# Will this change to a Trainium2 kernel pass its check?

The kernel runs 3 model parts in a row (swinl, fnetl, tinyllama) on the 8 cores of one Trainium2 chip. It is written with Tile and Bass and kept as a source tree under src/, which a build step joins into one file. The check builds it, runs it in the instruction-level simulator with the race detector on, and compares the outputs with a reference. The source before the change passes.

## The change

~~~diff
--- a/src/schedule.py
+++ b/src/schedule.py
@@ -117,14 +117,14 @@
     fourier.channels(k, 2, 0, both)
     fourier.send(k, 2)
     fourier.positions(k, 0, 2, 2, k.dve)
-    fourier.channels(k, 0, 4, both)
-    fourier.send(k, 0)
+    for a in range(2):
+        fourier.channels(k, a, (4, 0)[a], both)
+        fourier.send(k, a)
     tokens.begin_first(k, 2, 6)
     tokens.add(k, "yf2", 2, 6)
-    tokens.first(k, (2,), (6,), (lambda: fourier.channels(k, 1, 0, (k.act, k.act)), lambda: begin_first_rest(k)))
+    tokens.first(k, (2,), (6,), (lambda: tokens.begin_first(k, 0, 2), lambda: tokens.begin_first(k, 1, 3)))
     k.stream.pieces(3, k.at["yf2"])
     tokens.send_transposed(k, "xT2", t["x1hi"][:, 2, :], 2, k.at["x1hi2"], 7, k.dve)
-    fourier.send(k, 1)
     tokens.low_part(k, 2)
     for a in range(2):
         warm(k, 2, 7, hot(k))
@@ -138,7 +138,7 @@
         tokens.send_transposed(k, f"xT{a}", t["x1hi"][:, a, :], a, k.at[f"x1hi{a}"], (7, 6)[a], k.dve)
     for a in range(2):
         tokens.low_part(k, a)
-    k.stream.pieces(1, k.at["red2_2"])
+    k.stream.pieces(2, k.at["red2_2_sent"])
     tokens.begin_second(k, 2, 6)
     for i in range(3):
         mlp.down(k, "d", i, (0, 4)[i % 2], (k.act, k.act))
@@ -154,9 +154,6 @@
     fnetl_mlp.up(k, 0, 2, (2, 3))
     inputs.transposed(k)
     inputs.scale(k, 6)
-def begin_first_rest(k):
-    for a in range(2):
-        tokens.begin_first(k, a, 2 + a)
 def last_part(k):
     down.second_half(k)
     k.rank, k.rank_act = k.nc.sync.partition_id(), k.nc.scalar.partition_id()
~~~

## Review

The change reorders the sends and channels of fourier in src/schedule.py, takes tokens.begin_first for blocks 0 and 1 out of begin_first_rest into the two entries of meanwhile, and changes k.stream.pieces(1, red2_2) to pieces(2, red2_2_sent). What order do lines 85 to 164 of src/schedule.py give to these calls before the change?

~~~text
$ cat -n src/schedule.py | sed -n '85,164p'
85	    ln_in.more_columns(k)
86	    mix.transpose(k, 1, 5)
87	    oproj.add(k, 0)
88	    mix.transpose(k, 2, 3)
89	    oproj.add(k, 1)
90	    oproj.residual(k)
91	    oproj.add(k, 2)
92	    warm(k, 4, 7, hot(k, "w_v"))
93	    ln_mid.normalize(k)
94	    ln_mid.transposed(k)
95	    ln_mid.send(k, "c")
96	    ln_mid.to_channels(k)
97	    warm(k, 14, 7, hot(k, "w_v"))
98	    ln_mid.send(k, "d", k.at["h2cg"])
99	    k.stream.pieces(2, k.at["h2cg"], k.at["x1_1"], *(k.at[f"mix_got{m}_sent"] for m in range(3)))
100	    k.pe.wait(k.at["w_up1"])
101	    warm(k, 8, 7, hot(k))
102	    mlp.up(k, "c", (4, 5, 6))
103	    mlp.down_channels(k, (0, 1, 7))
104	    fourier.begin(k)
105	    mlp.up(k, "d", (4, 5, 6))
106	    tables.transpose(k, (0, 1, 7))
107	    warm(k, 2, 0, hot(k))
108	def fnetl(k):
109	    t, both = k.t, (k.dve, k.act)
110	    k.stream.pieces(1, k.at["redc2"])
111	    for i in range(3):
112	        fourier.add(k, i)
113	    warm(k, 2, 0, hot(k))
114	    fourier.send_rows(k)
115	    fourier.positions(k, 2, 1, 7, k.dve)
116	    warm(k, 2, 0, hot(k))
117	    fourier.channels(k, 2, 0, both)
118	    fourier.send(k, 2)
119	    fourier.positions(k, 0, 2, 2, k.dve)
120	    fourier.channels(k, 0, 4, both)
121	    fourier.send(k, 0)
122	    tokens.begin_first(k, 2, 6)
123	    tokens.add(k, "yf2", 2, 6)
124	    tokens.first(k, (2,), (6,), (lambda: fourier.channels(k, 1, 0, (k.act, k.act)), lambda: begin_first_rest(k)))
125	    k.stream.pieces(3, k.at["yf2"])
126	    tokens.send_transposed(k, "xT2", t["x1hi"][:, 2, :], 2, k.at["x1hi2"], 7, k.dve)
127	    fourier.send(k, 1)
128	    tokens.low_part(k, 2)
129	    for a in range(2):
130	        warm(k, 2, 7, hot(k))
131	        tokens.add(k, f"yf{a}", a, 2 + a)
132	    warm(k, 1, 7, hot(k))
133	    k.stream.pieces(5, k.at["xT2"])
134	    tokens.first(k, (0, 1), (2, 3), (lambda: fnetl_mlp.up(k, 2, 3, (4, 5, 0, 1)), tokens.nothing))
135	    fnetl_mlp.down(k, 2, 2, 4, both)
136	    fnetl_mlp.send(k, 2)
137	    for a in range(2):
138	        tokens.send_transposed(k, f"xT{a}", t["x1hi"][:, a, :], a, k.at[f"x1hi{a}"], (7, 6)[a], k.dve)
139	    for a in range(2):
140	        tokens.low_part(k, a)
141	    k.stream.pieces(1, k.at["red2_2"])
142	    tokens.begin_second(k, 2, 6)
143	    for i in range(3):
144	        mlp.down(k, "d", i, (0, 4)[i % 2], (k.act, k.act))
145	    warm(k, 2, 7, hot(k))
146	    tokens.add(k, "red2_2", 2, 6)
147	    tokens.second(k, (2,), (6,), (lambda: warm(k, 2, 7, hot(k)), lambda: mlp.critical_rows(k, 2)))
148	    tokens.send_transposed(k, "z", t["y1o"][:, 2, :], 2, k.at["y1o2"], 7, k.dve)
149	    k.stream.until("w_dn3_3", k.at["z_sent"])
150	    for i in range(3):
151	        mlp.send(k, "d", i)
152	    ln_mid.send(k, "e")
153	    inputs.squares(k)
154	    fnetl_mlp.up(k, 0, 2, (2, 3))
155	    inputs.transposed(k)
156	    inputs.scale(k, 6)
157	def begin_first_rest(k):
158	    for a in range(2):
159	        tokens.begin_first(k, a, 2 + a)
160	def last_part(k):
161	    down.second_half(k)
162	    k.rank, k.rank_act = k.nc.sync.partition_id(), k.nc.scalar.partition_id()
163	def tinyllama(k):
164	    gate_up.matmuls(k, range(4))
~~~

Lines 108 to 159 of src/schedule.py gave the old order: channels for 1 ran on two act entries inside tokens.first at line 124, and send 1 followed send_transposed xT2. Where in src are the functions channels, positions, send, begin_first, first, pieces, until and low_part defined?

~~~text
$ grep -rnE 'def (channels|positions|send|begin_first|first|add|pieces|until|low_part|begin_second|second|send_transposed|warm|hot|begin|send_rows|down|up)\(' src
src/swinl/ln_mid.py:43:def send(k, batch, *after):
src/swinl/mlp.py:6:def up(k, batch, banks):
src/swinl/mlp.py:31:def down(k, batch, i, b0, lanes):
src/swinl/mlp.py:61:def send(k, batch, i, *after):
src/swinl/mlp.py:93:def send_rows(k, *after):
src/swinl/oproj.py:1:def begin(k):
src/swinl/oproj.py:7:def add(k, m):
src/schedule.py:32:def hot(k, name="w_up1"):
src/common/warm.py:1:def warm(k, n, bank, data, width=512):
src/common/stream.py:8:    def add(self, loads):
src/common/stream.py:18:    def until(self, last, *after):
src/common/stream.py:22:    def pieces(self, n, *after):
src/common/consts.py:19:def first(k):
src/common/exchange.py:4:    def send(self, name, dst, src, *after, **form):
src/fnetl/tokens.py:8:def begin_first(k, a, bank):
src/fnetl/tokens.py:15:def begin_second(k, a, bank):
src/fnetl/tokens.py:23:def add(k, name, a, bank):
src/fnetl/tokens.py:59:def first(k, blocks, banks, meanwhile=(nothing, nothing)):
src/fnetl/tokens.py:62:def second(k, blocks, banks, meanwhile=(nothing, nothing)):
src/fnetl/tokens.py:65:def low_part(k, a):
src/fnetl/tokens.py:70:def send_transposed(k, name, src, a, ready, bank, lane):
src/fnetl/tokens.py:80:def send_rows(k, a, *after):
src/fnetl/mlp.py:4:def up(k, lo, hi, banks):
src/fnetl/mlp.py:20:def down(k, a, lo, b0, lanes):
src/fnetl/mlp.py:37:def send(k, a, *after):
src/fnetl/loads.py:8:def channels(k, name, side, rank):
src/fnetl/fourier.py:7:def begin(k):
src/fnetl/fourier.py:14:def add(k, i):
src/fnetl/fourier.py:34:def send_rows(k):
src/fnetl/fourier.py:36:def positions(k, lo, n, bank, lane):
src/fnetl/fourier.py:48:def channels(k, a, b0, lanes):
src/fnetl/fourier.py:63:def send(k, a, *after):
~~~

The grep placed channels, positions and send in src/fnetl/fourier.py, begin_first, add and first in src/fnetl/tokens.py, and pieces in src/common/stream.py. Which tiles, banks and waits do the lines of src/fnetl/fourier.py give to positions, channels and send?

~~~text
$ cat -n src/fnetl/fourier.py | sed -n '1,75p'
1	import concourse.bass as bass
2	from src.common.lanes import copy
3	from src.fnetl.config import OWN
4	X = (2, 3)
5	def block(k, a):
6	    return k.arena.bank(X[a // 2])[:, 128 * (a % 2) : 128 * (a % 2) + 128]
7	def begin(k):
8	    nc, t = k.nc, k.t
9	    k.take(*X)
10	    k.pe.wait(k.at["x1o"], k.at["consts"])
11	    for a in range(3):
12	        for lo, hi in ((0, OWN), (OWN, 128)):
13	            nc.tensor.matmul(block(k, a)[:, lo:hi], lhsT=t["ident"][:], rhs=t["x1o"][:, a, : hi - lo], start=a % 2 == 0 and lo == 0, stop=False, skip_group_check=True)
14	def add(k, i):
15	    nc, t = k.nc, k.t
16	    k.pe.wait(k.at[f"redc{i}"])
17	    one = t["wsel"][:, 128:144]
18	    for j in (2 * i, 2 * i + 1):
19	        for a in range(3):
20	            out, sel = block(k, a)[:, 16 * j : 16 * j + 16], one
21	            if i == 0:
22	                out = bass.AP(out.tensor, out.offset, [out.ap[0], [OWN, 2], [1, 16]])
23	                sel = one.unsqueeze(1).to_broadcast([128, 2, 16])
24	            inst = nc.tensor.matmul(out, lhsT=t["redc"][:, j, 128 * a : 128 * a + 128], rhs=sel, start=False, stop=True, skip_group_check=True)
25	    if i == 2:
26	        m = k.pe.mark(inst)
27	        k.dve.wait(m)
28	        k.act.wait(m)
29	        first = copy(k, k.dve, t["xs"][:, 0:2, :].rearrange("p a c -> p (a c)"), k.arena.bank(X[0])[:, :256])
30	        second = copy(k, k.act, t["xs"][:, 2, :], block(k, 2))
31	        k.give([first], X[0])
32	        k.give([second], X[1])
33	        k.at["xs"] = [first, second]
34	def send_rows(k):
35	    k.exchange.send("xrow", k.t["xrow"][:], k.t["xs"][:], k.at["xs"], rearrange="R (S b) a c -> S b a R c")
36	def positions(k, lo, n, bank, lane):
37	    nc, t = k.nc, k.t
38	    k.take(bank)
39	    k.pe.wait(k.at["xs"], *(k.at[f"tT{a}"] for a in range(3)))
40	    c = slice(128 * lo, 128 * (lo + n))
41	    out = k.arena.bank(bank)[:, : 256 * n].rearrange("p (j c) -> p j c", j=2)
42	    for a in range(3):
43	        inst = nc.tensor.matmul(out, lhsT=t["xs"][:, a, :], rhs=t["tT"][:, a, :, c], start=a == 0, stop=a == 2)
44	    lane.wait(k.pe.mark(inst))
45	    m = copy(k, lane, t["pq"][:, :, c], out)
46	    k.give([m], bank)
47	    k.at.update({f"pq{a}": m for a in range(lo, lo + n)})
48	def channels(k, a, b0, lanes):
49	    nc, t = k.nc, k.t
50	    k.take(b0, b0 + 1)
51	    k.pe.wait(k.at["cos_d"], k.at["sin_d"], k.at[f"pq{a}"])
52	    for j in range(2):
53	        for n in range(2):
54	            inst = nc.tensor.matmul(k.arena.bank(b0 + n), lhsT=t["pq"][:, j, 128 * a : 128 * a + 128], rhs=t["cs"][:, j, 512 * n : 512 * n + 512], start=j == 0, stop=j == 1)
55	            if j:
56	                k.at[f"yf_mm{a}_{n}"] = k.pe.mark(inst)
57	    done = []
58	    for n, lane in enumerate(lanes):
59	        lane.wait(k.at[f"yf_mm{a}_{n}"], k.at["x1o_sent"])
60	        done.append(copy(k, lane, t["part2"][:, a, 512 * n : 512 * n + 512], k.arena.bank(b0 + n)))
61	        k.give([done[n]], b0 + n)
62	    k.at[f"yf_part{a}"] = done
63	def send(k, a, *after):
64	    t = k.t
65	    k.exchange.send(f"yf{a}", t["red2"][:, a, :], t["part2"][:, a, :], k.at[f"yf_part{a}"], *after, rearrange="R (S b) f -> S (R b) f")
~~~

The grep placed begin_first, add, first, low_part and send_transposed in src/fnetl/tokens.py. Which banks, start flags and waits do its lines give, and at which point do the two entries of meanwhile run?

~~~text
$ cat -n src/fnetl/tokens.py | sed -n '1,80p'
1	from src.common import norm
2	from src.common.lanes import copy
3	from src.common.types import BF16, OP
4	def window(k, h):
5	    return k.t["wsel"][:, 128 - 16 * h : 256 - 16 * h]
6	def eps(k, bank):
7	    k.nc.tensor.matmul(k.arena.bank(bank)[:, 128:130], lhsT=k.t["ones_f"][:], rhs=k.t["eps_row"][:, :2], start=False, stop=False, skip_group_check=True)
8	def begin_first(k, a, bank):
9	    nc, t = k.nc, k.t
10	    k.take(bank)
11	    k.pe.wait(k.at["xrow"], k.at["consts"], k.at["mean8"], k.at["eps_row"])
12	    x = t["xrow"][:, a].rearrange("b r (j c) -> b j r c", c=16)
13	    for h in range(8):
14	        nc.tensor.matmul(k.arena.bank(bank)[:, :128], lhsT=window(k, h)[:16], rhs=x[:, h], start=h == 0, stop=False, skip_group_check=True)
15	def begin_second(k, a, bank):
16	    nc, t = k.nc, k.t
17	    k.take(bank)
18	    k.pe.wait(k.at[f"x1hi{a}"], k.at[f"x1lo{a}"], k.at["rows2"])
19	    v = k.arena.bank(bank)[:, :128]
20	    nc.tensor.matmul(v, lhsT=t["blk8"][:], rhs=t["rows2"][:, 4, :], start=True, stop=False, skip_group_check=True)
21	    for name in ("x1hi", "x1lo"):
22	        nc.tensor.matmul(v, lhsT=t["ident"][:], rhs=t[name][:, a, :], start=False, stop=False, skip_group_check=True)
23	def add(k, name, a, bank):
24	    nc, t = k.nc, k.t
25	    eps(k, bank)
26	    k.pe.wait(k.at[name])
27	    for h in range(8):
28	        inst = nc.tensor.matmul(k.arena.bank(bank)[:, :128], lhsT=window(k, h), rhs=t["red2"][:, a, 128 * h : 128 * h + 128], start=False, stop=h == 7, skip_group_check=True)
29	    k.at[f"v_{name}"] = k.pe.mark(inst)
30	def normalize(k, tiles, meanwhile):
31	    nc, t = k.nc, k.t
32	    v = {a: k.arena.bank(bank) for _, a, bank, _, _ in tiles}
33	    mv = {a: t["mv3"][:, a, :] for a in v}
34	    ready, rstd, done = {}, {}, []
35	    for name, a, *_ in tiles:
36	        k.dve.wait(k.at[f"v_{name}"], k.at["gains"])
37	        k.dve.then(nc.vector.bn_stats(out=t["st3"][:, a, :], in_=v[a][:, :128]))
38	        k.dve.then(nc.vector.bn_aggr(out=mv[a][:, 0:2], in_=t["st3"][:, a, :]))
39	        ready[a] = k.dve.mark(nc.vector.scalar_tensor_tensor(out=mv[a][:, 1:2], in0=mv[a][:, 0:1], scalar=mv[a][:, 0:1], in1=mv[a][:, 1:2], op0=OP.mult, op1=OP.add))
40	    meanwhile[0]()
41	    for a in v:
42	        k.pe.wait(ready[a])
43	        ready[a] = k.pe.mark(nc.tensor.matmul(v[a][:, 128:130], lhsT=t["mean8"][:], rhs=mv[a][:, 0:2], start=False, stop=True, skip_group_check=True))
44	    meanwhile[1]()
45	    for a in v:
46	        k.dve.wait(ready[a])
47	        k.dve.then(nc.vector.tensor_copy(mv[a][:, 2:4], v[a][:, 128:130]))
48	        m = k.dve.mark(nc.vector.scalar_tensor_tensor(out=mv[a][:, 4:5], in0=mv[a][:, 2:3], scalar=mv[a][:, 2:3], in1=mv[a][:, 3:4], op0=OP.mult, op1=OP.subtract, reverse1=True))
49	        rstd[a] = norm.rsqrt(k, mv[a][:, 5:6], mv[a][:, 4:5], m)
50	    for _, a, bank, i, _ in tiles:
51	        m = k.dve.mark(nc.vector.scalar_tensor_tensor(out=t["t1"][:, a, :], in0=v[a][:, :128], scalar=mv[a][:, 2:3], in1=t["gains"][:, i, :], op0=OP.subtract, op1=OP.mult))
52	        k.give([m], bank)
53	    for _, a, _, i, out in tiles:
54	        k.dve.wait(m, rstd[a])
55	        done.append(k.dve.mark(nc.vector.scalar_tensor_tensor(out=out, in0=t["t1"][:, a, :], scalar=mv[a][:, 5:6], in1=t["gains"][:, i + 1, :], op0=OP.mult, op1=OP.add)))
56	    return done
57	def nothing():
58	    pass
59	def first(k, blocks, banks, meanwhile=(nothing, nothing)):
60	    done = normalize(k, [(f"yf{a}", a, bank, 0, k.t["x1hi"][:, a, :]) for a, bank in zip(blocks, banks)], meanwhile)
61	    k.at.update({f"x1hi{a}": m for a, m in zip(blocks, done)})
62	def second(k, blocks, banks, meanwhile=(nothing, nothing)):
63	    done = normalize(k, [(f"red2_{a}", a, bank, 2, k.t["y1o"][:, a, :]) for a, bank in zip(blocks, banks)], meanwhile)
64	    k.at.update({f"y1o{a}": m for a, m in zip(blocks, done)})
65	def low_part(k, a):
66	    nc, t = k.nc, k.t
67	    m = k.dve.mark(nc.vector.scalar_tensor_tensor(out=t["x1f"][:, a, :], in0=t["t1"][:, a, :], scalar=t["mv3"][:, a, 5:6], in1=t["gains"][:, 1, :], op0=OP.mult, op1=OP.add))
68	    k.dve.wait(m, k.at[f"x1hi{a}"])
69	    k.at[f"x1lo{a}"] = k.dve.mark(nc.vector.tensor_tensor(out=t["x1lo"][:, a, :], in0=t["x1f"][:, a, :], in1=t["x1hi"][:, a, :], op=OP.subtract))
70	def send_transposed(k, name, src, a, ready, bank, lane):
71	    nc, t = k.nc, k.t
72	    k.take(bank)
73	    k.pe.wait(ready)
74	    pt = k.arena.bank(bank, dtype=BF16)[:, :128]
75	    m = k.pe.mark(nc.tensor.transpose(pt, src, t["ident"][:]))
76	    lane.wait(m)
77	    done = copy(k, lane, t["xTo"][:, a, :], pt)
78	    k.give([done], bank)
79	    k.exchange.send(name, t["xT"][:, a], t["xTo"][:, a, :], done, repeat="R p f -> S p R f")
80	def send_rows(k, a, *after):
~~~

The grep placed pieces and until in src/common/stream.py. How does pieces order loads after the waits that it is given?

~~~text
$ cat -n src/common/stream.py | sed -n '1,60p'
1	RING = 3
2	HEAD = 13
3	PIECE = 4096
4	class Stream:
5	    def __init__(self, k):
6	        self.k, self.n, self.queue, self.begun = k, 0, [], []
7	        self.ring = [k.tc.alloc_semaphore(f"load_{i}") for i in range(RING + HEAD)]
8	    def add(self, loads):
9	        for name, dst, src in loads:
10	            rows = dst.shape[1] if len(dst.shape) == 3 else 1
11	            step = rows
12	            while step > 1 and 2 * step * dst.shape[-1] > PIECE:
13	                step = -(-step // 2)
14	            for lo in range(0, rows, step):
15	                hi = min(lo + step, rows)
16	                part = (dst, src) if rows == 1 else (dst[:, lo:hi, :], src[:, lo:hi, :])
17	                self.queue.append((name if hi == rows else None, *part))
18	    def until(self, last, *after):
19	        self.k.sp.wait(*after)
20	        while self.issue() != last:
21	            pass
22	    def pieces(self, n, *after):
23	        self.k.sp.wait(*after)
24	        for _ in range(n):
25	            self.issue()
26	    def issue(self):
27	        k = self.k
28	        name, dst, src = self.queue.pop(0)
29	        i, turn = (RING + self.n, 0) if self.n < HEAD else ((self.n - HEAD) % RING, (self.n - HEAD) // RING)
30	        self.n += 1
31	        if turn:
32	            k.sp.wait((self.ring[i], 16 * turn))
33	        k.nc.sync.dma_start(out=dst, in_=src).then_inc(self.ring[i], 16)
34	        self.begun.append((self.ring[i], 16 * (turn + 1)))
35	        if name:
36	            k.at[name], self.begun = self.begun, []
37	        return name
38	class Side:
39	    def __init__(self, k, lane, name):
40	        self.k, self.lane, self.name, self.n = k, lane, name, 0
41	    def load(self, parts, *after):
42	        sem = self.k.tc.alloc_semaphore(f"{self.name}_{self.n}")
43	        self.n += 1
44	        self.lane.wait(*after)
45	        for dst, src in parts:
46	            self.lane.e.dma_start(out=dst, in_=src).then_inc(sem, 16)
47	        return sem, 16 * len(parts)
~~~

src/common/stream.py line 23 makes sp wait for the given marks, then n queued loads start, so two loads now follow red2_2_sent. src/fnetl lines show channels guarded by take, marks and x1o_sent. What does src/common/exchange.py store under a name and under name_sent?

~~~text
$ cat -n src/common/exchange.py | sed -n '1,60p'
1	class Exchange:
2	    def __init__(self, k):
3	        self.k, self.n = k, 0
4	    def send(self, name, dst, src, *after, **form):
5	        k, tc = self.k, self.k.tc
6	        got, sent = tc.alloc_semaphore(f"got_{self.n}", fresh=True), tc.alloc_semaphore(f"sent_{self.n}")
7	        self.n += 1
8	        k.pool.wait(*after)
9	        i = k.nc.gpsimd.remote_dma_broadcast_einops(dst, src, remote_sem=got, local_sem=sent, **form)
10	        k.at[name] = got, i.ins.remote_sem_inc()
11	        k.at[name + "_sent"] = sent, k.nc.gpsimd.remote_dma_broadcast_local_sem_inc
12	        k.sent.append(k.at[name + "_sent"])
~~~

src/common/exchange.py gives name its own got semaphore with remote increments and name_sent the local send end. Which loads fill the stream queue in the lines before 85 of src/schedule.py?

~~~text
$ cat -n src/schedule.py | sed -n '1,80p'
1	from src import stores
2	from src.common import consts
3	from src.common.kernel import Kernel
4	from src.common.types import ACT
5	from src.common.warm import warm
6	from src.fnetl import config as fnetl_config
7	from src.fnetl import fourier
8	from src.fnetl import loads as fnetl_loads
9	from src.fnetl import mlp as fnetl_mlp
10	from src.fnetl import plan as fnetl_plan
11	from src.fnetl import tables, tokens
12	from src.swinl import attention, ln_in, ln_mid
13	from src.swinl import loads as swinl_loads
14	from src.swinl import mix, mlp, oproj
15	from src.swinl import plan as swinl_plan
16	from src.tinyllama import down, gate_up, inputs
17	from src.tinyllama import loads as tiny_loads
18	from src.tinyllama import plan as tiny_plan
19	def run(tc, ins, outs):
20	    k = Kernel(tc, ins)
21	    k.put_dram(swinl_plan.DRAM)
22	    for plan in (consts.PLAN, swinl_plan.PLAN, fnetl_plan.PLAN, tiny_plan.PLAN):
23	        k.put(plan)
24	    done = {}
25	    with tc.tile_critical(name="stack", done=done):
26	        start(k)
27	        swinl(k)
28	        fnetl(k)
29	        tinyllama(k)
30	        k.close(done, stores.arrivals(k))
31	    stores.run(k, outs)
32	def hot(k, name="w_up1"):
33	    return k.t[name][:].rearrange("p k c -> p (k c)")[:, :512]
34	def start(k):
35	    nc, t = k.nc, k.t
36	    for loads in (
37	        swinl_loads.stream(k),
38	        swinl_loads.stream_out(k),
39	        swinl_loads.stream_mlp(k),
40	        fnetl_loads.stream_tables(k),
41	        fnetl_loads.stream(k),
42	        tiny_loads.stream_gate_up(k),
43	        tiny_loads.stream_down(k),
44	    ):
45	        k.stream.add(loads)
46	    nc.scalar.preload_act_table(ACT.Exp)
47	    swinl_loads.small(k)
48	    k.stream.until("w_k1")
49	    swinl_loads.tables(k, k.sp_side, 1, 2)
50	    k.stream.until("w_o")
51	    swinl_loads.small_late(k)
52	    fnetl_loads.small(k)
53	    tiny_loads.small(k)
54	    consts.first(k)
55	    k.pe.wait(k.at["ident"])
56	    warm(k, 46, 7, t["ident"], 128)
57	    ln_in.normalize(k)
58	    ln_in.columns(k)
59	    warm(k, 8, 7, t["ident"], 128)
60	    consts.reversal(k)
61	    k.at["v_ones"] = k.pool.mark(nc.gpsimd.memset(t["v"][:, :, :, 32:33], 1.0))
62	    nc.gpsimd.remote_dma_hostgen_rebase()
63	    ln_in.transposed(k)
64	    consts.windows(k)
65	    consts.small(k, fnetl_config.EPS)
66	    k.rank_pool = nc.gpsimd.partition_id()
67	def second_loads(k):
68	    k.stream.until("sin_t")
69	    swinl_loads.block(k, k.rank_pool, k.at["s2"])
70	    fnetl_loads.channels(k, "cos_d", k.pool_side, k.rank_pool)
71	def swinl(k):
72	    nc = k.nc
73	    attention.run(k, lambda: second_loads(k))
74	    k.exchange.send("x_got", k.t["x_got"][:], k.t["x_own"][:], k.at["x_own"], rearrange="R (S b) f -> S (R b) f")
75	    nc.scalar.preload_act_table(ACT.Gelu_apprx_tanh)
76	    fnetl_loads.channels(k, "sin_d", k.pool_side, k.rank_pool)
77	    k.stream.pieces(3, k.at["mix_got2_sent"], k.at["x_got_sent"])
78	    consts.one_hot(k, 7)
79	    tables.spread(k, 2)
80	    consts.mean8(k, 3)
~~~

The reads left open the memory of the stream targets and of part2, red2, pq, xs and xrow. Which tiles does src/fnetl/plan.py put in which regions, and at which byte offsets?

~~~text
$ cat -n src/fnetl/plan.py | sed -n '1,60p'
1	from src.common.types import BF16, F32
2	PLAN = [
3	    ("cs", "w_dft", 0, [128, 2, 1024], BF16),
4	    ("tT", "w_dft", 4096, [128, 3, 2, 384], BF16),
5	    ("t_rows", "w_dft", 8704, [128, 2, 3, 384], BF16),
6	    ("rows2", "x2", 14848, [8, 5, 128], BF16),
7	    ("w_up2", "w_mlp2", 0, [128, 8, 512], BF16),
8	    ("w_dn2", "w_mlp2", 8192, [128, 4, 1024], BF16),
9	    ("gains", "x2", 13824, [128, 4, 128], BF16),
10	    ("b_up2b", "const", 5280, [128, 4], BF16),
11	    ("b_up2", "const", 5312, [128, 4], F32),
12	    ("x1o", "w_dft", 30528, [128, 3, 96], BF16),
13	    ("xs", "w_dft", 29184, [128, 3, 128], BF16),
14	    ("pq", "w_dft", 27648, [128, 2, 384], BF16),
15	    ("xrow", "x2", 7680, [16, 3, 8, 128], BF16),
16	    ("part2", "w_o", 0, [128, 3, 1024], BF16),
17	    ("red2", "w_dft", 13312, [128, 3, 1024], BF16),
18	    ("x1hi", "w_o", 6144, [128, 3, 128], BF16),
19	    ("x1lo", "w_o", 6912, [128, 3, 128], BF16),
20	    ("y1o", "w_o", 7680, [128, 3, 128], BF16),
21	    ("st3", "w_dft", 32128, [128, 3, 6], F32),
22	    ("mv3", "w_dft", 32224, [128, 3, 8], F32),
23	    ("x1f", "w_in", 19200, [128, 3, 128], F32),
24	    ("hid2", "w_dft", 8704, [128, 4, 3, 128], BF16),
25	    ("t1", "w_dft", 11776, [128, 3, 128], F32),
26	    ("xTo", "w_dft", 31104, [128, 3, 128], BF16),
27	    ("xT", "w_dft", 19456, [128, 3, 8, 128], BF16),
28	    ("y1g", "out", 3072, [128, 2, 1024], BF16),
29	    ("z_rows", "out", 7168, [128, 1024], BF16),
30	]
~~~

src/fnetl/plan.py puts cs, xs, pq and red2 in w_dft, part2 in w_o and xrow in x2. The queue starts with loads of swinl and fnetl before those of tinyllama. In what order does src/tinyllama queue its load targets?

~~~text
$ grep -rnE . src/tinyllama/loads.py
1:from src.swinl.loads import tiled
2:def stream_down(k):
3:    t, src, out = k.t, k.ins["tinyllama_w_down"], []
4:    for i, (lo, hi) in enumerate(((0, 2), (2, 4), (4, 5))):
5:        out.append((f"w_dn3_{i}", t["w_dn3"][:, lo:hi, :], tiled(src[128 * lo : 128 * hi, :])))
6:    return out + [("w_dn3_3", t["w_dn3"][:64, 5, :], src[640:, :])]
7:def stream_gate_up(k):
8:    t, ins, out = k.t, k.ins, []
9:    for i in range(4):
10:        for name, src in (("w_gate", "tinyllama_w_gate"), ("w_up3", "tinyllama_w_up")):
11:            out.append((f"{name}{i}", t[name][:, 4 * i : 4 * i + 4, :], tiled(ins[src][512 * i : 512 * i + 512, :])))
12:    return out
13:def small(k):
14:    k.at["g_rows"] = k.sp_side.load([(k.t["g_rows"][:], k.ins["tinyllama_g_m"].rearrange("(k c) -> k c", c=128))])
~~~

The offsets of the targets themselves are still needed. Which tiles and zones does src/tinyllama/plan.py list?

~~~text
$ grep -rnE . src/tinyllama/plan.py
1:from src.common.types import BF16, F32
2:PLAN = [
3:    ("w_gate", "w_l3", 0, [128, 16, 704], BF16),
4:    ("w_up3", "w_l3", 22528, [128, 16, 704], BF16),
5:    ("w_dn3", "w_l3", 45056, [128, 6, 2048], BF16),
6:    ("g_rows", "const", 7168, [16, 128], BF16),
7:    ("g_col", "const", 7424, [128, 16], F32),
8:    ("ms", "const", 7488, [128, 8], F32),
9:    ("rms_own", "w_dft", 32320, [128, 2], F32),
10:    ("rms", "w_dft", 32352, [128, 2], F32),
11:    ("square", "w_dft", 32384, [128, 128], BF16),
12:    ("hT3", "w_dft", 0, [128, 16, 128], BF16),
13:    ("th", "w_dft", 4096, [128, 704], F32),
14:    ("hid3", "w_dft", 6912, [128, 704], BF16),
15:    ("hidT3", "w_in", 4608, [128, 6, 128], BF16),
16:    ("part3", "w_in", 6912, [128, 2048], BF16),
17:    ("y2", "w_in", 21248, [128, 512], BF16),
18:    ("gated", "w_dft", 8704, [128, 704], F32),
19:    ("red3", "x2", 17760, [96, 2048], BF16),
20:    *((f"y2g{n}", "x2", 7680 + 1024 * n, [128, 512], BF16) for n in range(4)),
21:]
~~~

src/tinyllama/plan.py puts w_up3 at 22528 of w_l3, so rows 10 and 11 start at 22528 + 10*1408 = 36608. Which tiles does src/swinl/plan.py put there, in w_o and in w_dft from 13312?

~~~text
$ cat -n src/swinl/plan.py | sed -n '1,70p'
1	from src.common.types import BF16, F32
2	DRAM = [("y0g", [768, 768], BF16)]
3	PLAN = [
4	    ("w_q", "w_in", 0, [128, 6, 384], BF16),
5	    ("w_k", "w_in", 4608, [128, 6, 384], BF16),
6	    ("w_v", "w_in", 9216, [128, 6, 384], BF16),
7	    ("vtab", "w_in", 13824, [128, 3, 480], BF16),
8	    ("w_o", "w_o", 0, [128, 6, 768], BF16),
9	    ("w_up1", "w_mlp1", 0, [128, 6, 384], BF16),
10	    ("w_dn1", "w_mlp1", 4608, [128, 3, 768], BF16),
11	    ("colb", "const", 1152, [128, 48], BF16),
12	    ("rows", "const", 1248, [6, 128], BF16),
13	    ("cols", "const", 1504, [128, 60], F32),
14	    ("b_o", "const", 1760, [1, 768], BF16),
15	    ("b_dn1", "const", 3296, [1, 768], BF16),
16	    ("st1", "const", 4832, [128, 2, 12], F32),
17	    ("mv1", "const", 4928, [128, 2, 4], F32),
18	    ("mx", "const", 4960, [128, 6, 4], F32),
19	    ("rs", "const", 5056, [128, 3, 8], F32),
20	    ("st2", "const", 5152, [128, 12], F32),
21	    ("mv2", "const", 5216, [128, 4], F32),
22	    ("xw", "w_in", 16704, [128, 2, 768], BF16),
23	    ("p", "w_in", 19776, [128, 2, 4, 256], BF16),
24	    ("xn", "w_l3", 0, [128, 2, 768], BF16),
25	    ("hT", "w_l3", 3072, [128, 6, 256], BF16),
26	    ("qT", "w_l3", 6144, [128, 3, 256], BF16),
27	    ("kT", "w_l3", 7680, [128, 3, 256], BF16),
28	    ("v", "w_l3", 9216, [128, 2, 12, 33], BF16),
29	    ("pT", "w_l3", 25088, [128, 4, 8, 128], BF16),
30	    ("mix", "w_l3", 14912, [128, 3, 2, 128], BF16),
31	    ("mix_got", "w_l3", 17984, [128, 3, 2, 128], BF16),
32	    ("mixT", "w_l3", 19520, [128, 2, 3, 4, 32], BF16),
33	    ("x_own", "w_l3", 33280, [128, 768], BF16),
34	    ("x_got", "w_l3", 21056, [128, 768], BF16),
35	    ("b_v", "w_l3", 24128, [1, 384], BF16),
36	    ("x1", "x2", 0, [128, 768], F32),
37	    ("xn2", "x2", 3072, [128, 768], BF16),
38	    ("y0", "x2", 4608, [128, 768], BF16),
39	    ("h2c", "x2", 6144, [128, 6, 48], BF16),
40	    ("h2d", "x2", 6720, [128, 6, 48], BF16),
41	    ("h2e", "x2", 7296, [128, 6, 32], BF16),
42	    ("h2cg", "w_l3", 45056, [128, 8, 6, 48], BF16),
43	    ("hidc", "w_l3", 49664, [128, 3, 3, 128], BF16),
44	    ("partc", "w_l3", 51968, [128, 6, 384], BF16),
45	    ("redc", "w_l3", 56576, [128, 6, 384], BF16),
46	    ("h2dg", "w_in", 0, [128, 8, 6, 48], BF16),
47	    ("hidd", "w_in", 4608, [128, 3, 3, 128], BF16),
48	    ("partd", "w_in", 6912, [128, 3, 768], BF16),
49	    ("redd", "w_in", 11520, [128, 3, 768], BF16),
50	    ("rede", "w_in", 16128, [128, 2, 768], BF16),
51	    ("h2eg", "w_in", 0, [128, 8, 6, 32], BF16),
52	    ("hide", "x2", 21856, [128, 3, 2, 128], BF16),
53	    ("parte", "w_dft", 27648, [128, 2, 768], BF16),
54	    ("x1c", "w_o", 0, [128, 768], BF16),
55	    ("y0ge", "out", 0, [128, 2, 768], BF16),
56	]
~~~

The plans list no tile at 36608 to 39424 of w_l3 except w_up3 itself: pT ends at 25088 + 8192 = 33280, x_own at 34816 and h2cg starts at 45056. The remaining writer of the mv3 columns is norm.rsqrt, whose engine no line has shown yet. On which engine does it run, and could it wait behind a send?

~~~text
$ grep -rnE . src/common/norm.py
1:from src.common.types import OP
2:def stats(k, st, chunks, *after):
3:    k.dve.wait(*after)
4:    for i, x in enumerate(chunks):
5:        m = k.dve.mark(k.nc.vector.bn_stats(out=st[:, 6 * i : 6 * i + 6], in_=x))
6:    return m
7:def finish(k, st, mv, eps, m):
8:    nc = k.nc
9:    k.dve.wait(m)
10:    k.dve.then(nc.vector.bn_aggr(out=mv[:, 0:2], in_=st))
11:    m = k.dve.mark(nc.vector.tensor_scalar_add(mv[:, 1:2], mv[:, 1:2], eps))
12:    return rsqrt(k, mv[:, 1:2], mv[:, 1:2], m)
13:def rsqrt(k, out, x, *after):
14:    k.pool.wait(*after)
15:    n = x.shape[0]
16:    return k.pool.mark(k.nc.gpsimd.tensor_tensor(out=out, in0=x, in1=k.t["neg_half"][:n, 0:1], op=OP.pow))
17:def shift(k, mv, *after):
18:    k.dve.wait(*after)
19:    return k.dve.mark(k.nc.vector.scalar_tensor_tensor(out=mv[:, 2:3], in0=mv[:, 0:1], scalar=-1.0, in1=mv[:, 1:2], op0=OP.mult, op1=OP.mult))
~~~

norm.rsqrt runs on pool at src/common/norm.py lines 13 to 16.

## Verdict

1. The change runs channels and send for block 1 right after block 0, splits its copies over dve and act, starts bank 2 in the first entry of meanwhile and leaves bank 3 to the second, and starts two loads after red2_2_sent instead of one after red2_2.
2. Banks: bank 2 is given at the positions copy (fourier.py 45-46), bank 3 at the act copy (line 32), banks 0 and 1 at the copies of channels 2 (line 61).
3. part2: each copying lane waits for its matmul and x1o_sent (line 59); x1c ends at 1536, part2 block 1 starts at 2048.
4. Early yf1 lands at 15360 to 17408 of w_dft; the plans show only red2 there. Its semaphore is fresh (exchange.py 6).
5. Loads, the heaviest risk: up3 rows 8-9 cover 33792 to 36608 of w_l3 and meet x_own (33280 to 34816), whose send sp awaited at schedule.py 77. Rows 10-11 cover 36608 to 39424, where no other tile lies. Later loads wait for z_sent, and z follows the red2_2 addition. The ring wait (stream.py 31-32) keeps counts exact.
6. Deadlock: red2_2_sent exists from line 136 before sp waits; pool needs yf_part1 before rsqrt, and neither dve nor act waits for that rsqrt earlier.
7. Still open: a limit on queued sends; it likely does not matter. The kernel likely passes.

Forecast: passes.

## The check

~~~text
tile_stack_swinl_fnetl_tinyllama.py: 37 modules, 1543 lines
Relative error of output 0 in the simulator: 4.289e-03
Relative error of output 1 in the simulator: 5.455e-03
Relative error of output 2 in the simulator: 6.889e-03
1 passed
~~~

## What the pass rests on

The check passed with the relative errors 4.289e-03, 5.455e-03 and 6.889e-03. Block 1 now reuses banks 0 and 1 before PE waits for yf2. Does the take at line 50 of src/fnetl/fourier.py carry that reuse?

The take at line 50 of src/fnetl/fourier.py makes PE wait for the copies of channels 2 out of banks 0 and 1 before channels 1 overwrites them. Before the change the wait for yf2 stood between the two. Now PE waits for pq1, a dve mark after the dve copy of bank 0, but nothing else read orders the act copy of bank 1. Without the take, the matmul of block 1 into bank 1 should race with that act copy.

~~~diff
--- a/src/fnetl/fourier.py
+++ b/src/fnetl/fourier.py
@@ -47,7 +47,8 @@
     k.at.update({f"pq{a}": m for a in range(lo, lo + n)})
 def channels(k, a, b0, lanes):
     nc, t = k.nc, k.t
-    k.take(b0, b0 + 1)
+    if a != 1:
+        k.take(b0, b0 + 1)
     k.pe.wait(k.at["cos_d"], k.at["sin_d"], k.at[f"pq{a}"])
     for j in range(2):
         for n in range(2):
~~~

The race detector should stop the run with a RaceCondition on PSUM bank 1, between the act copy of channels 2 and the PE matmul of channels 1.

~~~text
tile_stack_swinl_fnetl_tinyllama.py: 37 modules, 1544 lines
E   concourse.bass_interp.WorkerRaceCondition: Worker process crashed during simulation: 1 (exit code 1), 2 (exit code 1), 3 (exit code 1), 4 (exit code 1), 5 (exit code 1), 6 (exit code 1), 7 (exit code 1), 8 (exit code 1)
E   Worker 1 raised bass_rust.PsumBankConflict: PSUM bank conflict (core 0): PE WRITE(arena_psum) and the earlier Activation READ(arena_psum) both use PSUM bank 1, partitions 0-31, and nothing orders them: the earlier instruction is Activation instruction #74 and engine PE is only synchronized with Activation instructions through #73. Two engines may not access one 2048-byte PSUM bank within the same 32-partition quadrant at the same time, reads included and whether or not their bytes overlap (here partitions 0-127 on Activation and 0-127 on PE): the bank is one single-ported RAM per partition and the hardware does not arbitrate. On trn2 the NEFF runs to completion and NRT reports TRAINIUM_NC_ERROR_TYPE_PSUM_COLLISION (NRT_EXEC_COMPLETED_WITH_ERR, code 1004), a colliding read can return corrupted data and a colliding Activation or DVE write is mostly dropped; measured for every pairing of a PE write, an Activation read or write and a DVE read or write in one block, clean across quadrants and across banks. Order the two with a semaphore wait, or put them on different banks. (neuron-cc
E   Prior Instruction I-1184 : ACT TensorCopy wait:S[sent_6]>=16 out=[dt.bfloat16@timed_kernel/part2_172_set+2560:[[3072, 128], [1, 512]]] in=[dt.float32@arena_psum_set+512:[[4096, 128], [1, 512]]]  update:S[act_lane]++1 layer=timed_kernel
E   Current Instruction I-1206 :  PE Matmult out=[dt.float32@arena_psum_set+512:[[4096, 128], [1, 512]]] in=[dt.bfloat16@timed_kernel/cs_159_set+512:[[2048, 128], [1, 512]], dt.bfloat16@timed_kernel/pq_170_set+128:[[768, 128], [1, 128]]] start_tensor_calc=True stop_tensor_calc=False tile_size=(128, 128) tile_position=(0, 0)  layer=timed_kernel
E   Prior READ AP: PhysicalAccessPattern(ap=[[4096, 128], [1, 512]], offset=512, dtype=dt.float32, dynamic_ap_info=None, memref='arena_psum', memsetref='arena_psum_set', shape_register=None, bass_ap=None)
E   Current WRITE AP: PhysicalAccessPattern(ap=[[4096, 128], [1, 512]], offset=512, dtype=dt.float32, dynamic_ap_info=None, memref='arena_psum', memsetref='arena_psum_set', shape_register=None, bass_ap=None)
E   Prior Instruction Traceback:
E     File "test_sim_stack_swinl_fnetl_tinyllama.py", line 1161, in test_tile_stack_swinl_fnetl_tinyllama
E       _rtest()
E     File "test_sim_stack_swinl_fnetl_tinyllama.py", line 867, in test_tile_stack_swinl_fnetl_tinyllama
E       _ret = tile_stack_swinl_fnetl_tinyllama_kernel(tc, ins, outs)
E     File "src/main.py:6, in tile_stack_swinl_fnetl_tinyllama_kernel
E       schedule__run(tc, ins, outs)
E     File "src/schedule.py:28, in schedule__run
E       schedule__fnetl(k)
E     File "src/schedule.py:117, in schedule__fnetl
E       fnetl_fourier__channels(k, 2, 0, both)
E     File "src/fnetl/fourier.py:61, in fnetl_fourier__channels
E       done.append(common_lanes__copy(k, lane, t["part2"][:, a, 512 * n : 512 * n + 512], k.arena.bank(b0 + n)))
E     File "src/common/lanes.py:22, in common_lanes__copy
E       return lane.mark(k.nc.scalar.copy(dst, src) if lane is k.act else k.nc.vector.tensor_copy(dst, src))
E   Current Instruction Traceback:
E     File "test_sim_stack_swinl_fnetl_tinyllama.py", line 1161, in test_tile_stack_swinl_fnetl_tinyllama
E       _rtest()
E     File "test_sim_stack_swinl_fnetl_tinyllama.py", line 867, in test_tile_stack_swinl_fnetl_tinyllama
E       _ret = tile_stack_swinl_fnetl_tinyllama_kernel(tc, ins, outs)
E     File "src/main.py:6, in tile_stack_swinl_fnetl_tinyllama_kernel
E       schedule__run(tc, ins, outs)
E     File "src/schedule.py:28, in schedule__run
E       schedule__fnetl(k)
E     File "src/schedule.py:121, in schedule__fnetl
E       fnetl_fourier__channels(k, a, (4, 0)[a], both)
E     File "src/fnetl/fourier.py:55, in fnetl_fourier__channels
E       inst = nc.tensor.matmul(k.arena.bank(b0 + n), lhsT=t["pq"][:, j, 128 * a : 128 * a + 128], rhs=t["cs"][:, j, 512 * n : 512 * n + 512], start=j == 0, stop=j == 1)
E   (The other workers' errors are in this exception's `raised`, and on stderr.)
1 failed
~~~

## Why

In the changed src/schedule.py, channels for block 1 directly follows block 0's send and reuses PSUM banks 0 and 1, which channels for block 2 had filled. In src/fnetl/fourier.py, line 61 gives each bank back with the mark of its copy, and line 50 takes the banks before the matmuls. With that take skipped for block 1 alone, the run raised PsumBankConflict on bank 1: PE was synchronized with Activation only through #73, while the copy was #74. The runs do not isolate the loads after red2_2_sent, the earlier yf1 send or the moved begin_first calls.

The source before the change and the changed kernel, both with the take before block 1's matmuls, passed; the changed kernel without it failed, as nothing ordered PE's write to bank 1 after Activation's earlier read.

Read before the verdict: src/schedule.py:85-164, src/fnetl/fourier.py:1-75, src/fnetl/tokens.py:1-80, src/common/stream.py:1-60, src/common/exchange.py:1-60, src/schedule.py:1-80, src/fnetl/plan.py:1-60, src/swinl/plan.py:1-70.
